# Will this change to a Trainium2 kernel pass its check?

The kernel runs 3 model parts in a row (pe, gru, lumina) on the 8 cores of one Trainium2 chip. It is written with Tile and Bass and kept as a source tree under src/, which a build step joins into one file. The check builds it, runs it in the instruction-level simulator with the race detector on, and compares the outputs with a reference. The source before the change passes.

## The change

~~~diff
--- a/src/pe/attention.py
+++ b/src/pe/attention.py
@@ -81,11 +81,11 @@
     v = nc.vector
     s.fm.wait(v, 5)
     s.fm.up(v.tensor_reduce(out=t["fm"][:, 5:6], in_=t["fm"][:, 0:5], axis=AX.X, op=ALU.min))
-    warm(nc, a, t, 5)
+    warm(nc, a, t, 7)
     s.fm.wait(nc.tensor, 6)
     s.ex.wait(nc.tensor, PER * len(BLOCKS))
     s.fl.up(nc.tensor.matmul(a.bank(0, 128, rows=slice(0, 1)), lhsT=t["fm"][:, 5:6], rhs=k.ident32[:, :], start=True, stop=True))
-    warm(nc, a, t, 4)
+    warm(nc, a, t, 6)
 def report(nc, a, t, s):
     v = nc.vector
     s.fl.wait(v, 1)
--- a/src/pe/back.py
+++ b/src/pe/back.py
@@ -42,7 +42,8 @@
         for own in "eg":
             ln_m.rstd(nc, t, k, s, own)
         s.pj.wait(nc.sync, 1)
-        tk["w_down"] = load.down(nc, t, ins, stream, 0) + tk["w_down"]
+        late = load.down(nc, t, ins, stream, 1)
+        tk["w_down"] = load.down(nc, t, ins, stream, 0) + late
         s.pj.wait(nc.sync, 3)
         tk |= l_load.projections(nc, t, ins, stream)
         close(nc, a, s, done, "dve act pe pool", [(s.mv, ["modv", 3])], most=s.h2)
--- a/src/pe/front.py
+++ b/src/pe/front.py
@@ -7,14 +7,14 @@
 def names(op, *numbers):
     return " ".join(f"{op}{n}" for n in numbers)
 LAST = attention.PER * len(attention.BLOCKS)
-PE = """H14 T0 H3 c0 c1 H3 T1 H3 c2 H3 T2 B K0 T3 Q0 c3 c4 c5 T4 x0 V0 T5 V1 T6 K1 T7 T8 y0 K2 T9 x1 k0 q0
+PE = """H14 T0 H4 c0 H3 T1 H3 c1 H2 T2 c2 B K0 T3 Q0 c3 T4 x0 V0 c4 T5 V1 c5 T6 K1 T7 T8 y0 K2 T9 x1 k0 q0
         x2 K3 V2a x3 V2b k1 k2 k3 s0 Q1a V3a s1 s2 w0 Q1b s3 w1 V3b y1 q1 s4 w2 V4 w3 s5 w4 s6 w5 Q2a s7 s8 w6 Q2b
         s9 w7 s10 w8 y2 s11 w9 s12 w10 q2 s13 w11
         """ + " ".join(f"s{n + 2} w{n}" for n in range(12, LAST - 2)) + f" w{LAST - 2} w{LAST - 1}"
-ACT = "T0 c0 c1 T1 c2 W T2 B K0 T3 Q0 c3 c4 c5 T4 V0 T5 V1 T6 K1 T7 T8 K2 T9 K3 V2 e0 e1 e2 Q1 e3 V3 e4 V4 e5 e6 e7 Q2 " + names("e", *range(8, LAST))
-DVE = """S0 G0 N0 S1 G1 S2 N1 G2 A W N2 S3 G3 S4 N3 G4 x0 S5 N4 G5 X0 S6 N5 G6 S7 N6 G7 S8 N7 G8 S9 N8 G9 y0 N9
-         x1 Y0 x2 X1 k0 x3 X2 q0 X3 Z0 k1 k2 k3 y1 q1 Y1 Z1 f0 d0 f1 y2 f2 Y2 Z2 q2 f3 d1 f4 f5 d2 f6 f7 d3 d4"""
-POOL = "R0 D0 D1 R1 D2 R2 D3 D4 R3 D5 R4 R5 R6 R7 R8 R9"
+ACT = "T0 c0 T1 c1 W T2 c2 B K0 T3 Q0 c3 T4 V0 c4 T5 V1 c5 T6 K1 T7 T8 K2 T9 K3 V2 e0 e1 e2 Q1 e3 V3 e4 V4 e5 e6 e7 Q2 " + names("e", *range(8, LAST))
+DVE = """S0 G0 N0 S1 G1 S2 N1 G2 A W N2 S3 G3 S4 N3 G4 S5 x0 N4 G5 S6 X0 N5 G6 S7 N6 G7 S8 N7 G8 S9 N8 G9 y0 x1 N9
+         Y0 x2 X1 k0 x3 X2 q0 X3 Z0 k1 k2 k3 y1 q1 Y1 Z1 f0 d0 f1 y2 f2 Y2 Z2 q2 f3 d1 f4 f5 d2 f6 f7 d3 d4"""
+POOL = "R0 D0 R1 D1 R2 D2 R3 D3 R4 D4 R5 D5 R6 R7 R8 R9"
 TURNS = Turns(pe=PE, act=ACT, dve=DVE)
 UNIT = {"K": 0, "Q": 1, "k": 0, "q": 1, "x": 0, "y": 1, "X": 0, "Y": 1}
 def section(tc, a, t, k, ins, stream):
@@ -104,17 +104,16 @@
         load.tables(nc, t, ins, stream, tk, nc.scalar, 1)
         tk.update(load.second(nc, t, s, ins, stream, tk))
         tk.update(l_load.modulation(nc, t, ins, stream))
-        tk.update(load.rows(nc, t, ins, stream))
         s.bz.up(nc.gpsimd.memset(t["bvrow"][:, :], 0.0))
         pool(POOL)
         pe(PE)
         act(ACT)
         dve(DVE)
         attention.report(nc, a, t, s)
-        s.vv.wait(nc.sync, 5)
-        s.ro.wait(nc.sync, 7)
+        s.pv.wait(nc.sync, 5)
+        s.pj.wait(nc.sync, 7)
         tk["w_mod"].append(l_load.w_mod(nc, t, ins, stream, 2))
-        tk["w_down"] = load.down(nc, t, ins, stream, 1)
+        tk.update(load.rows(nc, t, ins, stream))
         close(nc, a, s, done, "dve act pe pool", [(s.fg, ["flag", "send"])])
     return tk
 
--- a/src/pe/load.py
+++ b/src/pe/load.py
@@ -16,12 +16,13 @@
     k["gb"] = [stream.load(act, t["gb_a"][:, j, :], ins[name].rearrange("(p j) -> p j", j=8)) for j, name in enumerate(("pe_g_a", "pe_b_a"))]
     k["b"] = [stream.load(act, t["braw"][:, j, :], ins[name][:].partition_broadcast(1)) for j, name in enumerate(("pe_b_q", "pe_b_k", "pe_b_v"))]
     return k
-def own_rows(nc, t, ins, pid):
+def own_rows(nc, t, ins):
+    pid = nc.gpsimd.partition_id()
     g = ins["pe_x"][c.FIRST :, :].rearrange("(t s) d -> t s d", t=c.STEPS)
     for s in range(c.STEPS):
-        nc.sync.dma_start(out=t["xo_g"][16 * s : 16 * s + 16, :], in_=g[s, bass.ds(pid * 16, 16), :])
+        nc.gpsimd.dma_start(out=t["xo_g"][16 * s : 16 * s + 16, :], in_=g[s, bass.ds(pid * 16, 16), :])
     for n in range(2):
-        nc.sync.dma_start(out=t["xo_e"][64 * n : 64 * n + 64, :], in_=ins["pe_x"][bass.ds(pid * 64, 64), 512 * n : 512 * n + 512])
+        nc.gpsimd.dma_start(out=t["xo_e"][64 * n : 64 * n + 64, :], in_=ins["pe_x"][bass.ds(pid * 64, 64), 512 * n : 512 * n + 512])
 def tables(nc, t, ins, stream, tk, queue, j):
     tk["cs"] += rope.load(stream, queue, ins[("pe_cos", "pe_sin")[j]], t["csrow"], j, ((0, 4), (512, 4), (1024, 2)))
 def second(nc, t, s, ins, stream, tk):
--- a/src/schedule.py
+++ b/src/schedule.py
@@ -33,16 +33,15 @@
     def before_mix():
         tk = front.section(tc, a, t, k, ins, stream)
         tc.no_sync_barrier()
-        pid = nc.sync.partition_id()
-        load.own_rows(nc, t, ins, pid)
+        load.own_rows(nc, t, ins)
         attention_true_max.again(tc, a, t, k)
-        return tk, pid
-    tk, pid = exchange.scatter(tc, [(t["recv"][:, :, :], t["send"][:, :, :])], body=before_mix)
+        return tk
+    tk = exchange.scatter(tc, [(t["recv"][:, :, :], t["send"][:, :, :])], body=before_mix)
     back.section(tc, a, t, k, ins, stream, tk)
     every = mod.gather(tc, t)
     mlp_section.section(tc, a, t, k, ins, stream, tk, every)
     tc.no_sync_barrier()
-    pid_act = nc.scalar.partition_id()
+    pid, pid_act = nc.sync.partition_id(), nc.scalar.partition_id()
     y0, y1 = pe_out.buffers(nc), gru_out.buffer(nc)
     to_first(tc, pe_out.sends_g(t, y0[0]), [y0[0][:, :]], "y0")
     tc.no_sync_barrier()
~~~

## Review

The change reorders the turn lists of front.py, moves loads between sync queue positions and moves own_rows to gpsimd. Which files make up src, so that each side of these orders can be opened?

~~~text
$ wc -l src/*
     1 src/NAME
   206 src/build.py
    50 src/common/arena.py
    15 src/common/attend.py
    51 src/common/consts.py
    22 src/common/exchange.py
    18 src/common/first.py
    17 src/common/norm.py
     4 src/common/order.py
    13 src/common/rope.py
    45 src/common/sems.py
    23 src/common/stream.py
    15 src/common/turns.py
     4 src/common/warm.py
     4 src/gru/config.py
    60 src/gru/drive.py
    29 src/gru/load.py
    49 src/gru/out.py
    27 src/gru/plan.py
    79 src/gru/recur.py
    89 src/gru/section.py
    40 src/lumina/attention.py
    34 src/lumina/attention_true_max.py
    26 src/lumina/bound.py
     6 src/lumina/config.py
    36 src/lumina/fold.py
    41 src/lumina/ln.py
    44 src/lumina/load.py
    49 src/lumina/mlp.py
    41 src/lumina/mod.py
     9 src/lumina/out.py
    72 src/lumina/plan.py
    28 src/lumina/proj.py
    68 src/lumina/qkv.py
    87 src/lumina/sections.py
    20 src/lumina/tables.py
     8 src/main.py
    94 src/pe/attention.py
    50 src/pe/attention_true_max.py
    48 src/pe/back.py
     9 src/pe/config.py
   119 src/pe/front.py
    62 src/pe/ln_a.py
    88 src/pe/ln_m.py
    51 src/pe/load.py
    42 src/pe/mlp.py
    51 src/pe/mlp_section.py
    13 src/pe/out.py
    63 src/pe/plan.py
    40 src/pe/proj.py
   122 src/pe/qkv.py
    65 src/schedule.py
  2347 total
~~~

The listing gave 52 files with src/pe/front.py at 119 lines. What do POOL turns R and D run, and what stands on the sync queue in lines 81 to 119?

~~~text
$ cat -n src/pe/front.py | sed -n '80,119p'
80	            elif op == "Z":
81	                qkv.bound(nc, t, s, TURNS, i)
82	            elif op == "d":
83	                attention.divide(nc, a, t, k, s, i)
84	            elif op == "f":
85	                proj.fold_scale(nc, t, s, stream, tk, i)
86	            else:
87	                qkv.combine(nc, a, t, s, TURNS, m)
88	    def pool(order):
89	        for op, i, _ in steps(order):
90	            if op == "R":
91	                ln_a.rstd(nc, t, k, s, i)
92	            else:
93	                qkv.duplicate(nc, t, s, stream, tk, i)
94	    done = {}
95	    a.used.clear()
96	    attention_true_max.expect_to_skip(tc)
97	    with tc.tile_critical(name="pe_front", done=done):
98	        tk.update(l_load.cond(nc, t, ins, stream))
99	        tk.update(load.first(nc, t, ins, stream))
100	        load.tables(nc, t, ins, stream, tk, nc.gpsimd, 0)
101	        pe("H6 M")
102	        mod.silu(nc, a, t, s)
103	        nc.scalar.preload_act_table_set("natural_log_exp_and_others")
104	        load.tables(nc, t, ins, stream, tk, nc.scalar, 1)
105	        tk.update(load.second(nc, t, s, ins, stream, tk))
106	        tk.update(l_load.modulation(nc, t, ins, stream))
107	        tk.update(load.rows(nc, t, ins, stream))
108	        s.bz.up(nc.gpsimd.memset(t["bvrow"][:, :], 0.0))
109	        pool(POOL)
110	        pe(PE)
111	        act(ACT)
112	        dve(DVE)
113	        attention.report(nc, a, t, s)
114	        s.vv.wait(nc.sync, 5)
115	        s.ro.wait(nc.sync, 7)
116	        tk["w_mod"].append(l_load.w_mod(nc, t, ins, stream, 2))
117	        tk["w_down"] = load.down(nc, t, ins, stream, 1)
118	        close(nc, a, s, done, "dve act pe pool", [(s.fg, ["flag", "send"])])
119	    return tk
~~~

Lines 114 and 115 of front.py held the sync queue by s.vv 5 and s.ro 7. Which semaphores and tiles do table_block, store_block, project and combine in qkv.py wait on and raise, and at which counts?

~~~text
$ cat -n src/pe/qkv.py | sed -n '1,80p'
1	from concourse import mybir
2	from src.common import rope
3	from src.pe import config as c
4	AF = mybir.ActivationFunctionType
5	ALU = mybir.AluOpType
6	AX = mybir.AxisListType
7	OPS = ("KQ", "kq", "xy", "XY")
8	BANK = (2, 3, 2, 3, 7, 6, 2)
9	TURN_BANK = (4, 5, 4, 7, 5, 6, 7)
10	BEFORE = {2: ("XY", 0), 3: ("XY", 1), 6: ("XY", 2)}
11	TURN_BEFORE = {2: ("kq", 0), 4: ("kq", 1), 6: ("XY", 4), 3: ("kq", 6), 5: ("XY", 5)}
12	V_BANK = 6
13	def unit(m):
14	    name = "Q" if m % 2 else "K"
15	    return (0 if m % 2 else 1), *c.GROUPS[name][m // 2], name
16	def group(name, row):
17	    return 2 * max(g for g, (at, _) in enumerate(c.GROUPS[name]) if at <= row) + (name == "Q")
18	def count(turns, engine, ops, m):
19	    return turns(engine, ops, ops[m % 2], m // 2)
20	def duplicate(nc, t, s, stream, tk, x):
21	    stream.need(nc.gpsimd, tk["cs"][x])
22	    j, _, w, tile = block(x)
23	    for h in range(2):
24	        last = rope.duplicate(nc, t["csrow"], t["csdup"], slice(tile, tile + w), j, h)
25	    s.cd.up(last)
26	def block(x):
27	    return x // 3, *((0, 4, 0), (512, 4, 4), (1024, 2, 8))[x % 3]
28	def table_block(nc, a, t, k, s, x):
29	    j, at, w, tile = block(x)
30	    s.cd.wait(nc.tensor, x + 1)
31	    s.cs.wait(nc.tensor, x - 1)
32	    for n in range(w):
33	        last = nc.tensor.transpose(a.bank_bf(4 + x % 2, 128, at=128 * n), t["csdup"][:, j, tile + n, :], k.ident)
34	    s.ct.up(last)
35	def store_block(nc, a, t, s, x):
36	    j, at, w, _ = block(x)
37	    s.ct.wait(nc.scalar, x + 1)
38	    out = t[("cosT", "sinT")[j]][:, at : at + 128 * w].rearrange("q (p n) -> q p n", n=w)
39	    s.cs.up(nc.scalar.copy(out, a.bank_bf(4 + x % 2, 128 * w).rearrange("q (n p) -> q p n", n=w)))
40	def freed(nc, s, turns, by):
41	    if by:
42	        ops, m = by
43	        (s.nk if ops == "XY" else s.t1).wait(nc.tensor, count(turns, "dve", ops, m))
44	def project(nc, a, t, s, turns, m, part=""):
45	    col, at, n, _ = unit(m)
46	    s.ws.wait(nc.tensor, 8)
47	    s.ht.wait(nc.tensor, (at + n) // 128)
48	    freed(nc, s, turns, BEFORE.get(m))
49	    s.vv.wait(nc.tensor, 5 if m == 5 else 0)
50	    for ch in range(4 if part == "b" else 0, 4 if part == "a" else c.K):
51	        last = nc.tensor.matmul(a.bank(BANK[m], n), lhsT=t["wqkv"][:, col, ch, :], rhs=t["hT"][:, ch, at : at + n], start=ch == 0, stop=ch == c.K - 1, skip_group_check=True)
52	    if part != "a":
53	        s.pj.up(last)
54	def add_bias(nc, a, t, s, turns, m):
55	    col, at, n, _ = unit(m)
56	    s.be.wait(nc.scalar, 1)
57	    s.pj.wait(nc.scalar, count(turns, "pe", "KQ", m))
58	    s.qb.up(nc.scalar.activation(t["qk0"][:, col, at : at + n], a.bank(BANK[m], n), AF.Identity, bias=t["beff"][:, col : col + 1]))
59	def rotate(nc, a, t, k, s, turns, m):
60	    col, at, n, _ = unit(m)
61	    s.qb.wait(nc.tensor, count(turns, "act", "KQ", m))
62	    s.cs.wait(nc.tensor, 6)
63	    freed(nc, s, turns, TURN_BEFORE.get(m))
64	    s.rt.up(nc.tensor.matmul(a.bank(TURN_BANK[m], n), lhsT=k.rot, rhs=t["qk0"][:, col, at : at + n], start=True, stop=True, skip_group_check=True))
65	def combine(nc, a, t, s, turns, m):
66	    col, at, n, name = unit(m)
67	    cols, turn = slice(at, at + n), count(turns, "dve", "kq", m)
68	    q, tmp = t["qk0"][:, col, cols], t["rope_tmp"][:, turn % 2, 0:n]
69	    s.cs.wait(nc.vector, 6)
70	    s.ro.wait(nc.vector, turn - 2)
71	    s.rt.wait(nc.vector, count(turns, "pe", "kq", m))
72	    s.t1.up(nc.vector.tensor_tensor(out=tmp, in0=a.bank(TURN_BANK[m], n), in1=t["sinT"][:, cols], op=ALU.mult))
73	    s.qc.up(nc.vector.tensor_tensor(out=q, in0=q, in1=t["cosT"][:, cols], op=ALU.mult))
74	    s.qc.wait(nc.vector, turn)
75	    s.ro.up(nc.vector.tensor_tensor(out=t[name][:, cols], in0=q, in1=tmp, op=ALU.add))
76	MARGIN = 1 + 1 / 64
77	K_ALL, Q_UNITS, OTHER, BIAS, LARGER = 4, 5, 8, 11, 14
78	def square(nc, t, s, turns, m):
79	    col, at, n, _ = unit(m)
80	    q = t["qk0"][:, col, at : at + n]
~~~

The change edits own_rows and moves load.rows and load.down. Which tiles do rows, down, second, first and tables in src/pe/load.py write, on which queue and behind which waits?

~~~text
$ cat -n src/pe/load.py | sed -n '1,51p'
1	from concourse import bass
2	from src.common import rope
3	from src.pe import config as c
4	VECS = (("pe_g_m", 0, 8), ("pe_b_m", 8, 8), ("pe_b_up", 16, 32))
5	BC = ("pe_ls_a", "pe_ls_m", "pe_b_down")
6	def first(nc, t, ins, stream):
7	    k = {"w": [], "cs": []}
8	    sp, act = nc.sync, nc.scalar
9	    x = ins["pe_x"].rearrange("(n p) d -> p n d", p=128)
10	    weights = {1: (1, "pe_w_k"), 2: (0, "pe_w_q"), 3: (2, "pe_w_v")}
11	    for i in range(c.TILES):
12	        k["x", i] = stream.load(sp, t["x"][:, i, :], x[:, i, :])
13	        if i in weights:
14	            m, name = weights[i]
15	            k["w"].append(stream.load(sp, t["wraw"][:, m, :, :], ins[name].rearrange("(p j) n -> p j n", j=8)))
16	    k["gb"] = [stream.load(act, t["gb_a"][:, j, :], ins[name].rearrange("(p j) -> p j", j=8)) for j, name in enumerate(("pe_g_a", "pe_b_a"))]
17	    k["b"] = [stream.load(act, t["braw"][:, j, :], ins[name][:].partition_broadcast(1)) for j, name in enumerate(("pe_b_q", "pe_b_k", "pe_b_v"))]
18	    return k
19	def own_rows(nc, t, ins, pid):
20	    g = ins["pe_x"][c.FIRST :, :].rearrange("(t s) d -> t s d", t=c.STEPS)
21	    for s in range(c.STEPS):
22	        nc.sync.dma_start(out=t["xo_g"][16 * s : 16 * s + 16, :], in_=g[s, bass.ds(pid * 16, 16), :])
23	    for n in range(2):
24	        nc.sync.dma_start(out=t["xo_e"][64 * n : 64 * n + 64, :], in_=ins["pe_x"][bass.ds(pid * 64, 64), 512 * n : 512 * n + 512])
25	def tables(nc, t, ins, stream, tk, queue, j):
26	    tk["cs"] += rope.load(stream, queue, ins[("pe_cos", "pe_sin")[j]], t["csrow"], j, ((0, 4), (512, 4), (1024, 2)))
27	def second(nc, t, s, ins, stream, tk):
28	    k = {}
29	    for ticket in tk["w"] + tk["cs"] + tk["gb"] + tk["b"]:
30	        stream.need(nc.sync, ticket)
31	    k["vec"] = [stream.load(nc.sync, t["vrow"][row : row + n, :], ins[name].rearrange("(c p) -> c p", p=128)) for name, row, n in VECS]
32	    k["ls_a"] = row(nc, t, ins, stream, 0)
33	    w_o, w_up = (ins[n].rearrange("(c p) n -> p c n", p=128) for n in ("pe_w_o", "pe_w_up"))
34	    k["w_o"] = [stream.load(nc.sync, t["w_o"][:, 4 * m : 4 * m + 4, :], w_o[:, 4 * m : 4 * m + 4, :]) for m in range(2)]
35	    for half in range(2):
36	        k["w_up", half] = [stream.load(nc.sync, t[f"w_up{half}"][:, 2 * m : 2 * m + 2, :], w_up[:, 2 * m : 2 * m + 2, 2048 * half : 2048 * half + 2048]) for m in range(4)]
37	    k["b_o"] = stream.load(nc.sync, t["b_o"][:, :], ins["pe_b_o"][:].partition_broadcast(1))
38	    s.hr.wait(nc.sync, c.TILES)
39	    return k
40	def row(nc, t, ins, stream, j):
41	    return stream.load(nc.sync, t["bc_g"][:, j, :], ins[BC[j]][:].partition_broadcast(128))
42	def rows(nc, t, ins, stream):
43	    k = {"bc": [row(nc, t, ins, stream, j) for j in (1, 2)], "bc_e": []}
44	    for n in range(2):
45	        for ticket in k["bc"]:
46	            stream.need(nc.sync, ticket)
47	        k["bc_e"].append(stream.load(nc.sync, t["bc_e"][64 * n : 64 * n + 64, :, :], t["bc_g"][64 * n : 64 * n + 64, 1:3, 512 * n : 512 * n + 512]))
48	    return k
49	def down(nc, t, ins, stream, part):
50	    w = ins["pe_w_down"].rearrange("(c p) n -> p c n", p=128)
51	    return [stream.load(nc.sync, t["w_down"][:, 4 * m : 4 * m + 4, :], w[:, 4 * m : 4 * m + 4, :]) for m in range(4 * part, 4 * part + 4)]
~~~

The change shifts which load of w_down runs where in back.py. What does back.py wait for on the sync queue before load.down with parts 0 and 1, and what does it do with the tickets?

~~~text
$ cat -n src/pe/back.py | sed -n '1,48p'
1	from src.common.sems import Sems, close
2	from src.common.warm import warm
3	from src.lumina import load as l_load
4	from src.lumina import mod
5	from src.pe import ln_m, load, proj
6	def section(tc, a, t, k, ins, stream, tk):
7	    nc = tc.nc
8	    s = Sems(tc, "pb", own="h2 mv fin", pe="vt mb pj fm tr", act="vec xc", dve="pp st ag fi fo hr", pool="ve rs")
9	    done = {}
10	    a.used.clear()
11	    with tc.tile_critical(name="pe_back", done=done):
12	        mod.product(nc, a, t, s, stream, tk, range(12))
13	        mod.bias(nc, a, t, s, stream, tk)
14	        ln_m.vectors(nc, a, t, k, s, stream, tk)
15	        proj.seed(nc, a, t, k, s)
16	        proj.project(nc, a, t, s, "e")
17	        proj.project(nc, a, t, s, "g", 0)
18	        ln_m.fold_mix(nc, a, t, k, s)
19	        proj.project(nc, a, t, s, "g", 1)
20	        ln_m.transpose(nc, a, t, k, s, "e")
21	        warm(nc, a, t, 7, 6)
22	        ln_m.transpose(nc, a, t, k, s, "g")
23	        warm(nc, a, t, 4, 6)
24	        ln_m.store_vectors(nc, a, t, s)
25	        mod.store(nc, a, t, s)
26	        proj.keep(nc, a, t, s, "e")
27	        for n in range(2):
28	            proj.keep(nc, a, t, s, "g", n)
29	        for own in "eg":
30	            ln_m.store(nc, a, t, s, nc.scalar, own)
31	        proj.prepare(nc, t, s, stream, tk)
32	        ln_m.stats(nc, a, t, s, "e")
33	        ln_m.aggregate(nc, t, s, "e")
34	        ln_m.stats(nc, a, t, s, "g", 0)
35	        ln_m.fold_out(nc, a, t, s)
36	        ln_m.normalize(nc, t, s, "e")
37	        ln_m.stats(nc, a, t, s, "g", 1)
38	        ln_m.aggregate(nc, t, s, "g")
39	        ln_m.store(nc, a, t, s, nc.vector, "e")
40	        ln_m.normalize(nc, t, s, "g")
41	        ln_m.store(nc, a, t, s, nc.vector, "g")
42	        for own in "eg":
43	            ln_m.rstd(nc, t, k, s, own)
44	        s.pj.wait(nc.sync, 1)
45	        tk["w_down"] = load.down(nc, t, ins, stream, 0) + tk["w_down"]
46	        s.pj.wait(nc.sync, 3)
47	        tk |= l_load.projections(nc, t, ins, stream)
48	        close(nc, a, s, done, "dve act pe pool", [(s.mv, ["modv", 3])], most=s.h2)
~~~

The moved loads w_down part 1 and rows need their placement. Where does src/pe/plan.py place w_down, xo_g, xo_e, the row tiles and the tiles of the attention section, and which tiles overlap there?

~~~text
$ cat -n src/pe/plan.py | sed -n '1,63p'
1	from src.common.arena import BF, F32, I32
2	PLAN = {
3	    "x": ("A", 0, (128, 10, 1024), BF),
4	    "hT": ("A", 20480, (128, 8, 1280), BF),
5	    "wraw": ("A", 40960, (128, 3, 8, 128), BF),
6	    "wqkv": ("A", 47104, (128, 3, 8, 128), BF),
7	    "hrow0": ("A", 53248, (128, 1024), BF),
8	    "hrow1": ("A", 55296, (128, 1024), BF),
9	    "hrow2": ("D", 30720, (128, 1024), BF),
10	    "qk0": ("A", 57344, (128, 2, 1280), BF),
11	    "csrow": ("A", 62464, (128, 2, 10, 32), BF),
12	    "w_down": ("A", 0, (128, 32, 1024), BF),
13	    "w_up0": ("B", 0, (128, 8, 2048), BF),
14	    "w_up1": ("B", 32768, (128, 8, 2048), BF),
15	    "w_o": ("C", 0, (128, 8, 1024), BF),
16	    "vec": ("D", 3136, (128, 48), F32),
17	    "gain": ("D", 3328, (128, 8), F32),
18	    "gb_a": ("D", 3424, (128, 2, 8), BF),
19	    "mv": ("D", 3456, (128, 16, 2), F32),
20	    "rs": ("D", 3584, (128, 16), F32),
21	    "beff": ("D", 3648, (128, 4), F32),
22	    "raw": ("D", 3680, (128, 2, 12), F32),
23	    "ksm": ("D", 3360, (128, 16), F32),
24	    "fm": ("D", 3808, (128, 8), F32),
25	    "flag": ("D", 3840, (1, 1), I32),
26	    "fmx": ("D", 2912, (128, 2, 3), F32),
27	    "cosT": ("D", 4096, (128, 1280), BF),
28	    "sinT": ("D", 6656, (128, 1280), BF),
29	    "Q": ("D", 9216, (128, 1280), BF),
30	    "K": ("D", 11776, (128, 1280), BF),
31	    "csdup": ("D", 19456, (128, 2, 10, 128), BF),
32	    "V": ("D", 14336, (128, 10, 192), BF),
33	    "bvrow": ("D", 18176, (128, 128), BF),
34	    "braw": ("D", 28672, (1, 3, 128), BF),
35	    "sq0": ("D", 25600, (128, 512), BF),
36	    "sq1": ("D", 26624, (128, 512), BF),
37	    "rope_tmp": ("D", 32768, (128, 2, 512), BF),
38	    "PT": ("D", 19456, (128, 3, 1024), BF),
39	    "nmx": ("D", 27648, (128, 10, 2), BF),
40	    "nmT": ("D", 28160, (128, 256), BF),
41	    "rc": ("D", 30720, (128, 2, 256), F32),
42	    "cl": ("D", 61440, (128, 2, 256), F32),
43	    "send": ("D", 34816, (128, 8, 160), BF),
44	    "recv": ("D", 37376, (128, 8, 160), BF),
45	    "xo_g": ("D", 39936, (96, 1024), BF),
46	    "xo_e": ("D", 41984, (128, 512), BF),
47	    "bc_g": ("D", 43008, (128, 3, 1024), BF),
48	    "b_o": ("D", 49152, (1, 1024), BF),
49	    "bc_e": ("D", 53248, (128, 2, 512), BF),
50	    "xb_g": ("D", 55296, (96, 1024), F32),
51	    "xb_e": ("D", 59392, (128, 512), F32),
52	    "h2T": ("D", 61440, (128, 8, 160), BF),
53	    "ones": ("D", 64000, (128, 128), BF),
54	    "vrow": ("D", 64256, (48, 128), BF),
55	    "hid": ("D", 4096, (128, 32, 160), BF),
56	    "lb_o": ("D", 19456, (1, 1024), BF),
57	    "bb_g": ("D", 19456, (96, 1024), F32),
58	    "bb_e": ("D", 23552, (128, 512), F32),
59	    "h2_g": ("D", 25600, (96, 1024), BF),
60	    "h2_e": ("D", 27648, (128, 512), BF),
61	    "y_g": ("D", 28672, (96, 1024), BF),
62	    "y_e": ("D", 30720, (128, 512), BF),
63	}
~~~

plan.py places w_down at A 0 across x, hT, wraw, wqkv, hrow0, hrow1, qk0 and csrow. The warm calls before and after the matmul that raises s.fl grow from 5 to 7 and from 4 to 6. Which waits stand before them in lines 1 to 80 of src/pe/attention.py?

~~~text
$ cat -n src/pe/attention.py | sed -n '1,80p'
1	from concourse import mybir
2	from src.common import attend
3	from src.common.warm import warm
4	from src.pe import config as c
5	from src.pe.qkv import BIAS, count, group
6	AF = mybir.ActivationFunctionType
7	ALU = mybir.AluOpType
8	AX = mybir.AxisListType
9	BLOCKS = (0, 256, 512, 768, 1024)
10	Q, PER = 256, 5
11	FLOOR, UNSAFE = 2.0**-60, 2.0**-58
12	def head(h):
13	    return slice(64 * h, 64 * h + 64)
14	def pair_of(n):
15	    return (0, 4)[n % 2]
16	def scores(nc, a, t, s, turns, n):
17	    b = n // PER
18	    units = (group("Q", BLOCKS[b]), group("K", 256 * (n % PER)))
19	    s.ex.wait(nc.tensor, n - 1)
20	    s.ro.wait(nc.tensor, max(count(turns, "dve", "kq", m) for m in units))
21	    if n == 0:
22	        s.ht.wait(nc.tensor, 10)
23	    if n == 1:
24	        s.t1.wait(nc.tensor, max(count(turns, "dve", "kq", m) for m in (2, 4)))
25	    q = slice(BLOCKS[b], BLOCKS[b] + Q)
26	    for kt in range(2):
27	        j = 2 * (n % PER) + kt
28	        for h in range(2):
29	            last = nc.tensor.matmul(a.bank(pair_of(n) + h, Q, at=Q * kt), lhsT=t["K"][head(h), 128 * j : 128 * j + 128], rhs=t["Q"][head(h), q], start=True, stop=True, skip_group_check=True)
30	    s.st2.up(last)
31	def exponentials(nc, a, t, s, n):
32	    u = group("Q", BLOCKS[n // PER]) // 2
33	    s.bd.wait(nc.scalar, u + 1)
34	    s.st2.wait(nc.scalar, n + 1)
35	    s.po.wait(nc.scalar, n - 2)
36	    s.ex.up(nc.scalar.activation(t["PT"][:, n % 3, :], a.bank(pair_of(n), 1024), AF.Exp, bias=t["ksm"][:, BIAS + u : BIAS + u + 1], scale=c.SCALE))
37	def weigh(nc, a, t, s, turns, n):
38	    b = n // PER
39	    s.ex.wait(nc.tensor, n + 1)
40	    if n % PER == 0:
41	        s.nd.wait(nc.tensor, 2 * b - 2)
42	    if n in (0, PER):
43	        s.nk.wait(nc.tensor, count(turns, "dve", "XY", 6 if n == 0 else 3))
44	    s.vv.wait(nc.tensor, min(n + 1, 5))
45	    for kt in range(2):
46	        j = 2 * (n % PER) + kt
47	        for h in range(2):
48	            last = nc.tensor.matmul(a.bank(2 + b % 2, Q, at=Q * h), lhsT=t["V"][:, j, 64 * h : 64 * h + 128], rhs=t["PT"][:, n % 3, 512 * h + Q * kt : 512 * h + Q * kt + Q],
49	                                    start=j == 0 and h == 0, stop=j == c.TILES - 1, skip_group_check=True)
50	    s.po.up(last)
51	def slots(t, b, h):
52	    at = BLOCKS[b]
53	    if at < c.FIRST:
54	        return t["send"][head(h), at // 64 : at // 64 + 4, c.G :], lambda x: x.rearrange("p (r i) -> p r i", r=4)
55	    step = (at - c.FIRST) // 128
56	    out = t["send"][head(h), :, 0 : c.G].rearrange("p r (t i) -> p t r i", t=6)[:, step : step + 2, :, :]
57	    return out, lambda x: x.rearrange("p (t r i) -> p t r i", t=2, r=8)
58	def divide(nc, a, t, k, s, b):
59	    v, bank, last = nc.vector, 2 + b % 2, b + 1 == len(BLOCKS)
60	    s.po.wait(v, PER * b + PER)
61	    cl, rc = t["cl"][:, b % 2, :], t["rc"][:, b % 2, :]
62	    for h in range(2):
63	        s.cl.up(v.tensor_scalar(cl[head(h)], a.bank(bank, Q, rows=head(1 - h), at=Q * h), FLOOR, None, ALU.max))
64	    s.cl.wait(v, 2 * b + 2)
65	    s.fm.up(v.tensor_reduce(out=t["fm"][:, b : b + 1], in_=cl, axis=AX.X, op=ALU.min))
66	    if last:
67	        s.cl.wait(nc.scalar, 2 * b + 2)
68	        s.rc.wait(nc.scalar, b - 1)
69	        s.nd.wait(nc.scalar, 2 * b - 2)
70	        s.ln.wait(nc.scalar, s.ln.up(attend.log_sums(nc, cl, rc)))
71	        s.ln.up(attend.inverse(nc, rc))
72	        cross_minimum(nc, a, t, k, s)
73	        s.ln.wait(v, 2)
74	    else:
75	        s.rc.up(v.reciprocal(rc, cl))
76	        s.rc.wait(v, b + 1)
77	    for h in range(2):
78	        out, cut = slots(t, b, h)
79	        s.nd.up(attend.weigh(nc, out, cut(a.bank(bank, Q, rows=head(h), at=Q * h)), cut(rc[head(h)])))
80	def cross_minimum(nc, a, t, k, s):
~~~

mod.product in back.py runs range(12) over w_mod. Which tickets and banks does src/lumina/mod.py use?

~~~text
$ cat -n src/lumina/mod.py | sed -n '1,41p'
1	from concourse import mybir
2	from src.common import exchange
3	from src.common.arena import F32
4	from src.lumina import config as c
5	AF = mybir.ActivationFunctionType
6	ALU = mybir.AluOpType
7	def turn_cond(nc, a, t, k, s, stream, tk):
8	    stream.need(nc.tensor, tk["cond"])
9	    s.qt.up(nc.tensor.transpose(a.bank_bf(6, 12), t["lvrow"][:, :], k.ident[0:12, 0:12]))
10	def silu(nc, a, t, s):
11	    s.qt.wait(nc.scalar, 1)
12	    s.qs.up(nc.scalar.activation(t["condb"][:, :], a.bank_bf(6, 12), AF.Silu))
13	def product(nc, a, t, s, stream, tk, chunks):
14	    for ch in chunks:
15	        stream.need(nc.tensor, tk["w_mod"][ch // 4])
16	        for n in range(3):
17	            last = nc.tensor.matmul(a.bank(7, c.W, rows=slice(32 * n, 32 * n + 1)), lhsT=t["condb"][:, ch : ch + 1], rhs=t["w_mod"][:, ch, c.W * n : c.W * n + c.W], start=ch == 0, stop=False)
18	def bias(nc, a, t, s, stream, tk):
19	    for n in range(3):
20	        row = slice(32 * n, 32 * n + 1)
21	        stream.need(nc.tensor, tk["b_mod"][n])
22	        last = nc.tensor.matmul(a.bank(7, c.W, rows=row), lhsT=t["ones"][row, 0:1], rhs=t["bmod"][row, :], start=False, stop=True)
23	    s.mb.up(last)
24	def store(nc, a, t, s):
25	    s.mb.wait(nc.scalar, 1)
26	    for n in range(3):
27	        row = slice(32 * n, 32 * n + 1)
28	        s.mv.up(nc.scalar.copy(t["modv"][row, :], a.bank(7, c.W, rows=row)))
29	def gather(tc, t):
30	    every = tc.nc.dram_tensor("mod_all", [8, 3, c.W], F32)
31	    exchange.gather(tc, every[:, :, :], t["modv"][0:65:32, :], "R p f -> S R p f")
32	    return every[:, :, :]
33	def columns(nc, a, t, k, s, stream, ticket):
34	    stream.need(nc.tensor, ticket)
35	    s.mt.up(nc.tensor.transpose(a.bank(0, 72), t["modrow"][:, :], k.ident32[0:72, 0:72]))
36	def store_columns(nc, a, t, s):
37	    s.mt.wait(nc.vector, 1)
38	    ps = a.bank(0, 72)
39	    nc.vector.tensor_copy(t["modT"][:, :], ps)
40	    nc.vector.tensor_copy(t["modb"][:, :], ps)
41	    s.mc.up(nc.vector.tensor_scalar(t["scaleT"][:, :], ps, 1.0, None, ALU.add))
~~~

back.py waits on the sync queue for pb.pj 1 before w_down. Which matmul raises pb.pj, and which waits of src/pe/proj.py precede it on the tensor engine?

~~~text
$ cat -n src/pe/proj.py | sed -n '1,40p'
1	from concourse import mybir
2	from src.pe import config as c
3	ALU = mybir.AluOpType
4	OWN = {"g": 96, "e": 128}
5	def bc(t, own, name):
6	    i = ("ls_m", "b_down").index(name)
7	    return t["bc_" + own][0 : OWN[own], i + 1 if own == "g" else i, :]
8	def place(a, own, n=0):
9	    return a.bank(n, rows=slice(0, 96)) if own == "g" else a.bank(2)
10	def fold_scale(nc, t, s, stream, tk, ch):
11	    stream.need(nc.vector, tk["ls_a"])
12	    stream.need(nc.vector, tk["w_o"][ch // 4])
13	    s.wo.up(nc.vector.tensor_tensor(out=t["w_o"][:, ch, :], in0=t["w_o"][:, ch, :], in1=t["bc_g"][:, 0, :], op=ALU.mult))
14	def prepare(nc, t, s, stream, tk):
15	    for ticket in (tk["b_o"], tk["ls_a"]):
16	        stream.need(nc.vector, ticket)
17	    s.pp.up(nc.vector.tensor_tensor(out=t["lb_o"][:, :], in0=t["bc_g"][0:1, 0, :], in1=t["b_o"][:, :], op=ALU.mult))
18	def seed(nc, a, t, k, s):
19	    pe = nc.tensor
20	    s.pp.wait(pe, 1)
21	    for own, n in (("e", 0), ("g", 0), ("g", 1)):
22	        m, cols = OWN[own], slice(512 * n, 512 * n + 512)
23	        pe.matmul(place(a, own, n), lhsT=k.ident[0:m, 0:m], rhs=t["xo_" + own][:, cols], start=True, stop=False, skip_group_check=True)
24	        if own == "g":
25	            pe.matmul(place(a, own, n), lhsT=t["ones"][0:1, 0:96], rhs=t["lb_o"][:, cols], start=False, stop=False, skip_group_check=True)
26	        else:
27	            for f in range(2):
28	                pe.matmul(a.bank(2, rows=slice(64 * f, 64 * f + 64)), lhsT=t["ones"][0:1, 0:64], rhs=t["lb_o"][:, 512 * f : 512 * f + 512], start=False, stop=False, skip_group_check=True)
29	def project(nc, a, t, s, own, n=0):
30	    for ch in range(8):
31	        if own == "g":
32	            last = nc.tensor.matmul(place(a, own, n), lhsT=t["recv"][:, ch, 0 : c.G], rhs=t["w_o"][:, ch, 512 * n : 512 * n + 512], start=False, stop=ch == 7, skip_group_check=True)
33	        else:
34	            for f in range(2):
35	                last = nc.tensor.matmul(a.bank(2, rows=slice(64 * f, 64 * f + 64)), lhsT=t["recv"][:, ch, c.G :], rhs=t["w_o"][:, ch, 512 * f : 512 * f + 512], start=False, stop=ch == 7, skip_group_check=True)
36	    s.pj.up(last)
37	READY = {("e", 0): 1, ("g", 0): 2, ("g", 1): 3}
38	def keep(nc, a, t, s, own, n=0):
39	    s.st.wait(nc.scalar, READY[own, n])
40	    s.xc.up(nc.scalar.copy(t["xb_" + own][:, 512 * n : 512 * n + 512], place(a, own, n)))
~~~

proj.seed reads xo_g and xo_e without a ticket, and pb.pj comes after recv is read. Where are the tiles bc_g and bc_e read, and which lines wait for tickets bc and bc_e?

~~~text
$ grep -rnE 'bc\(|"bc|bc_|"ls"|tk\.(values|items|get|pop)|stream\.need\(' src
src/pe/proj.py:5:def bc(t, own, name):
src/pe/proj.py:7:    return t["bc_" + own][0 : OWN[own], i + 1 if own == "g" else i, :]
src/pe/proj.py:11:    stream.need(nc.vector, tk["ls_a"])
src/pe/proj.py:12:    stream.need(nc.vector, tk["w_o"][ch // 4])
src/pe/proj.py:13:    s.wo.up(nc.vector.tensor_tensor(out=t["w_o"][:, ch, :], in0=t["w_o"][:, ch, :], in1=t["bc_g"][:, 0, :], op=ALU.mult))
src/pe/proj.py:16:        stream.need(nc.vector, ticket)
src/pe/proj.py:17:    s.pp.up(nc.vector.tensor_tensor(out=t["lb_o"][:, :], in0=t["bc_g"][0:1, 0, :], in1=t["b_o"][:, :], op=ALU.mult))
src/pe/mlp.py:15:            stream.need(pe, ticket)
src/pe/mlp.py:27:        stream.need(nc.tensor, tk["w_down"][m // 4])
src/pe/mlp.py:40:    s.fy.up(nc.vector.tensor_tensor(out=tmp, in0=a.bank(2 + n if own == "g" else 6, rows=rows), in1=bc(t, own, "ls_m")[:, cols], op=ALU.mult))
src/pe/plan.py:47:    "bc_g": ("D", 43008, (128, 3, 1024), BF),
src/pe/plan.py:49:    "bc_e": ("D", 53248, (128, 2, 512), BF),
src/pe/ln_m.py:11:        stream.need(nc.tensor, ticket)
src/pe/ln_m.py:84:        s.bb.up(nc.vector.tensor_tensor(out=t["bb_" + own][:, :], in0=bc(t, own, "ls_m"), in1=bc(t, own, "b_down"), op=ALU.mult))
src/pe/ln_a.py:7:    stream.need(nc.vector, tk["gb"][0])
src/pe/ln_a.py:12:        stream.need(pe, ticket)
src/pe/ln_a.py:30:        stream.need(eng, ticket)
src/pe/ln_a.py:38:    stream.need(nc.vector, tk["x", i])
src/pe/load.py:30:        stream.need(nc.sync, ticket)
src/pe/load.py:41:    return stream.load(nc.sync, t["bc_g"][:, j, :], ins[BC[j]][:].partition_broadcast(128))
src/pe/load.py:43:    k = {"bc": [row(nc, t, ins, stream, j) for j in (1, 2)], "bc_e": []}
src/pe/load.py:45:        for ticket in k["bc"]:
src/pe/load.py:46:            stream.need(nc.sync, ticket)
src/pe/load.py:47:        k["bc_e"].append(stream.load(nc.sync, t["bc_e"][64 * n : 64 * n + 64, :, :], t["bc_g"][64 * n : 64 * n + 64, 1:3, 512 * n : 512 * n + 512]))
src/pe/qkv.py:21:    stream.need(nc.gpsimd, tk["cs"][x])
src/gru/drive.py:23:            stream.need(pe, ticket)
src/gru/drive.py:45:        stream.need(pe, ticket)
src/gru/drive.py:53:        stream.need(nc.tensor, ticket)
src/gru/recur.py:10:            stream.need(pe, ticket)
src/gru/section.py:57:            stream.need(nc.vector, ticket)
src/gru/out.py:9:        stream.need(nc.tensor, ticket)
src/gru/out.py:27:        stream.need(pool, ticket)
src/lumina/proj.py:10:        stream.need(nc.tensor, ticket)
src/lumina/proj.py:22:        stream.need(v, ticket)
src/lumina/tables.py:4:        stream.need(nc.gpsimd, ticket)
src/lumina/mlp.py:9:            stream.need(nc.tensor, ticket)
src/lumina/mlp.py:27:        stream.need(nc.tensor, ticket)
src/lumina/bound.py:10:        stream.need(v, ticket)
src/lumina/mod.py:8:    stream.need(nc.tensor, tk["cond"])
src/lumina/mod.py:15:        stream.need(nc.tensor, tk["w_mod"][ch // 4])
(45 lines in all)
~~~

Which waits stand in ln_m.py, and which of them wait for the bc loads?

~~~text
$ cat -n src/pe/ln_m.py | sed -n '1,80p'
1	from concourse import mybir
2	from src.common import norm
3	from src.pe import config as c
4	from src.pe.proj import OWN, READY, bc, place
5	AF = mybir.ActivationFunctionType
6	ALU = mybir.AluOpType
7	SLOT = {"g": 10, "e": 11}
8	ORDER = {"e": 1, "g": 2}
9	def vectors(nc, a, t, k, s, stream, tk):
10	    for ticket in tk["vec"]:
11	        stream.need(nc.tensor, ticket)
12	    s.vt.up(nc.tensor.transpose(a.bank_bf(3, 48, at=64), t["vrow"][:, :], k.ident[0:48, 0:48]))
13	def store_vectors(nc, a, t, s):
14	    s.vt.wait(nc.scalar, 1)
15	    s.vec.up(nc.scalar.copy(t["vec"][:, :], a.bank_bf(3, 48, at=64)))
16	def mv(t, own):
17	    return t["mv"][0 : OWN[own], SLOT[own], :]
18	def rs(t, own):
19	    return t["rs"][0 : OWN[own], SLOT[own] : SLOT[own] + 1]
20	def stats(nc, a, t, s, own, n=0):
21	    s.pj.wait(nc.vector, READY[own, n])
22	    raw = t["raw"][0 : OWN[own], SLOT[own] - 10, 6 * n : 6 * n + 6]
23	    s.st.up(nc.vector.bn_stats(out=raw, in_=place(a, own, n)))
24	def aggregate(nc, t, s, own):
25	    parts = 2 if own == "g" else 1
26	    s.st.wait(nc.vector, READY[own, parts - 1])
27	    s.ag.up(nc.vector.bn_aggr(out=mv(t, own), in_=t["raw"][0 : OWN[own], SLOT[own] - 10, 0 : 6 * parts]))
28	    if own == "e":
29	        s.ag.wait(nc.vector, 1)
30	        s.fi.up(norm.fold_in(nc, mv(t, "e")))
31	def fold_mix(nc, a, t, k, s):
32	    s.fi.wait(nc.tensor, 1)
33	    s.vec.wait(nc.tensor, 1)
34	    s.fm.up(norm.fold_mix(nc, a.bank(3, 2), k.mix2, mv(t, "e")))
35	def fold_out(nc, a, t, s):
36	    s.fm.wait(nc.vector, 1)
37	    s.fo.up(nc.vector.tensor_copy(mv(t, "e"), a.bank(3, 2)))
38	    s.fo.wait(nc.vector, 1)
39	    s.fo.up(norm.fold_out(nc, mv(t, "e")))
40	def rstd(nc, t, k, s, own):
41	    if own == "g":
42	        s.ag.wait(nc.gpsimd, 2)
43	    else:
44	        s.fo.wait(nc.gpsimd, 2)
45	    s.rs.up(norm.rstd(nc, mv(t, own)[:, 1:2], rs(t, own), k.mhalf[0 : OWN[own], 0:1], c.EPS, s.ve, 1.0 if own == "g" else -1.0))
46	def normalize(nc, t, s, own):
47	    s.rs.wait(nc.vector, ORDER[own])
48	    s.xc.wait(nc.vector, 1 if own == "e" else 3)
49	    s.hr.up(norm.normalize(nc, t["h2_" + own][:, :], t["xb_" + own][:, :], mv(t, own)[:, 0:1], rs(t, own)))
50	def transpose(nc, a, t, k, s, own):
51	    h = t["h2_" + own]
52	    s.hr.wait(nc.tensor, ORDER[own])
53	    if own == "g":
54	        for ch in range(c.K):
55	            ps = a.bank_bf(4 + ch // 5, 96, at=128 * (ch % 5))
56	            last = nc.tensor.transpose(ps, h[:, 128 * ch : 128 * ch + 128], k.ident[0:96, 0:96])
57	            if ch in (4, 7):
58	                s.tr.up(last)
59	    else:
60	        s.fo.wait(nc.tensor, 1)
61	        for j in range(4):
62	            last = nc.tensor.transpose(a.bank_bf(3 - j // 2, 128, at=128 * (j % 2)), h[:, 128 * j : 128 * j + 128], k.ident)
63	            if j % 2:
64	                s.tr.up(last)
65	def scale(nc, t, s, eng, ch, out, ps):
66	    g, b = t["vec"][:, ch : ch + 1], t["vec"][:, 8 + ch : 9 + ch]
67	    if eng is nc.scalar:
68	        s.h2.up(eng.activation(out, ps, AF.Identity, bias=b, scale=g))
69	    else:
70	        s.h2.up(eng.tensor_scalar(out, ps, g, b, ALU.mult, ALU.add))
71	def store(nc, a, t, s, eng, own):
72	    on_act = eng is nc.scalar
73	    s.vec.wait(eng, 1)
74	    s.tr.wait(eng, 2 * ORDER[own] if on_act else 2 * ORDER[own] - 1)
75	    if own == "g":
76	        for ch in range(5, 8) if on_act else range(5):
77	            scale(nc, t, s, eng, ch, t["h2T"][:, ch, 0:96], a.bank_bf(4 + ch // 5, 96, at=128 * (ch % 5)))
78	    else:
79	        for j in range(2, 4) if on_act else range(2):
80	            for f in range(2):
~~~

The stream.need lines show no reader of tickets bc or bc_e outside rows itself, where sync waits for bc alone. ln_m.py was printed to line 80, and the read of bc is line 84. Which waits stand in lines 80 to 88 before that read on the vector engine?

~~~text
$ cat -n src/pe/ln_m.py | sed -n '80,88p'
80	            for f in range(2):
81	                scale(nc, t, s, eng, 4 * f + j, t["h2T"][:, 4 * f + j, 96:160], a.bank_bf(3 - j // 2, 64, at=128 * (j % 2) + 64 * f))
82	def prepare(nc, t, s):
83	    for own in "ge":
84	        s.bb.up(nc.vector.tensor_tensor(out=t["bb_" + own][:, :], in0=bc(t, own, "ls_m"), in1=bc(t, own, "b_down"), op=ALU.mult))
85	def residual(nc, t, s):
86	    s.bb.wait(nc.vector, 2)
87	    for own in "ge":
88	        s.xm.up(nc.vector.tensor_tensor(out=t["xb_" + own][:, :], in0=t["xb_" + own][:, :], in1=t["bb_" + own][:, :], op=ALU.add))
~~~

prepare itself holds no wait before line 84, so an order for rows would have to come from elsewhere. The w_mod part 2 ticket, awaited by mod.product, now precedes rows on the sync queue. No line of prepare shows any later sync completion awaited before ln_m.py line 84. Does the check report that read of bc_g or bc_e as a data race?

## Verdict

1. The change reorders turns, moves rows behind w_mod part 2, moves w_down part 1 into back, and puts own_rows on gpsimd.
2. w_down part 1 now waits for pb.pj 1. PE waited for ro and vv in scores and weigh before that. The point of w_down part 1 is closed.
3. Row tiles: ln_m.prepare, line 84, reads bc_g rows 1 and 2 and bc_e without a wait or ticket. The grep of stream.need showed sync alone waiting for bc, and no reader waiting for bc_e. Front's close names dve, act, pe and pool, not sync.
4. Before, w_mod part 2 and own_rows followed rows on sync. mod.product waits for that ticket, and Tile likely waits for xo_g before proj.seed, so PE, pb.pj and DVE stats carried the order on.
5. Now w_mod part 2 precedes rows and own_rows left sync. No line read lets DVE learn of rows. This weighs most: likely a data race at line 84.
6. Open: gpsimd DMAs beside the exchange, and whether Tile adds a wait there.

Forecast: data race.

## The check

~~~text
tile_stack_pe_gru_lumina.py: 50 modules, 2192 lines
E   concourse.bass_interp.WorkerRaceCondition: Worker process crashed during simulation: 1 (exit code 1), 2 (exit code 1), 3 (exit code 1), 4 (exit code 1), 5 (exit code 1), 6 (exit code 1), 7 (exit code 1), 8 (exit code 1)
E   Worker 1 raised bass_rust.RaceCondition: Single-core race (core 0)
E   READ(timed_kernel/bc_g_150) without proper synchronization with prior op WRITE(timed_kernel/bc_g_150) that updates load_SP_10 to 48, but this READ only waited on load_SP_10 >= 32. The prior op is SDMA packets on HWDGE queue of SP (qSPDynamicHW) engines 0,1,2,3,4,5,6,7,8,9,10,11,12,13,14,15 (#34 on engine 0).
E   Prior Instruction I-1461 :  SP DMACopy wait:S[load_SP_10]>=32 out=[dt.bfloat16@timed_kernel/bc_g_150_set+1024:[[3072, 128], [1, 1024]]] in=[dt.bfloat16@pe_ls_m_set:[[0, 128], [1, 1024]]] queue=qSPDynamicHW mode=Copy oob_is_err=True cce_op=AluOpType.bypass single_packet=False ant_dge_precooked=True  update:S[load_SP_10]+=16 layer=timed_kernel
E   Current Instruction I-2818 : DVE TensorTensor out=[dt.float32@timed_kernel/bb_g_160_set:[[1024, 96], [1, 1024]]] in=[dt.bfloat16@timed_kernel/bc_g_150_set+1024:[[3072, 96], [1, 1024]], dt.bfloat16@timed_kernel/bc_g_150_set+2048:[[3072, 96], [1, 1024]]] op=AluOpType.mult  update:S[dve_8]++1 layer=timed_kernel
E   Prior WRITE AP: PhysicalAccessPattern(ap=[[3072, 128], [1, 1024]], offset=1024, dtype=dt.bfloat16, dynamic_ap_info=None, memref='timed_kernel/bc_g_150', memsetref='timed_kernel/bc_g_150_set', shape_register=None, bass_ap=None)
E   Current READ AP: PhysicalAccessPattern(ap=[[3072, 96], [1, 1024]], offset=1024, dtype=dt.bfloat16, dynamic_ap_info=None, memref='timed_kernel/bc_g_150', memsetref='timed_kernel/bc_g_150_set', shape_register=None, bass_ap=None)
E   Shadow view of prior WRITE:653
E   Shadow view of current READ:922
E   Prior Instruction Traceback:
E     File "test_sim_stack_pe_gru_lumina.py", line 1161, in test_tile_stack_pe_gru_lumina
E       _rtest()
E     File "test_sim_stack_pe_gru_lumina.py", line 867, in test_tile_stack_pe_gru_lumina
E       _ret = tile_stack_pe_gru_lumina_kernel(tc, ins, outs)
E     File "src/main.py:8, in tile_stack_pe_gru_lumina_kernel
E       schedule__run(tc, ins, outs)
E     File "src/schedule.py:39, in schedule__run
E       tk = common_exchange__scatter(tc, [(t["recv"][:, :, :], t["send"][:, :, :])], body=before_mix)
E     File "src/common/exchange.py:6, in common_exchange__scatter
E       made = body()
E     File "src/schedule.py:34, in before_mix
E       tk = pe_front__section(tc, a, t, k, ins, stream)
E     File "src/pe/front.py:116, in pe_front__section
E       tk.update(pe_load__rows(nc, t, ins, stream))
E     File "src/pe/load.py:44, in pe_load__rows
E       k = {"bc": [pe_load__row(nc, t, ins, stream, j) for j in (1, 2)], "bc_e": []}
E     File "src/pe/load.py:42, in pe_load__row
E       return stream.load(nc.sync, t["bc_g"][:, j, :], ins[pe_load__BC[j]][:].partition_broadcast(128))
E     File "src/common/stream.py:15, in load
E       queue.dma_start(out=out, in_=in_).then_inc(sem, 16)
E   Current Instruction Traceback:
E     File "test_sim_stack_pe_gru_lumina.py", line 1161, in test_tile_stack_pe_gru_lumina
E       _rtest()
E     File "test_sim_stack_pe_gru_lumina.py", line 867, in test_tile_stack_pe_gru_lumina
E       _ret = tile_stack_pe_gru_lumina_kernel(tc, ins, outs)
E     File "src/main.py:8, in tile_stack_pe_gru_lumina_kernel
E       schedule__run(tc, ins, outs)
E     File "src/schedule.py:42, in schedule__run
E       pe_mlp_section__section(tc, a, t, k, ins, stream, tk, every)
E     File "src/pe/mlp_section.py:40, in pe_mlp_section__section
...
E     File "src/pe/ln_m.py:84, in pe_ln_m__prepare
E       s.bb.up(nc.vector.tensor_tensor(out=t["bb_" + own][:, :], in0=pe_proj__bc(t, own, "ls_m"), in1=pe_proj__bc(t, own, "b_down"), op=pe_ln_m__ALU.mult))
E   caused by RuntimeError: in instruction I-2818: OpDebugInfo(OpDebugInfoData { op_name: None, tensorizer_id: None, filename: Some("tile_stack_pe_gru_lumina.py"), lineno: Some(1662), bass_funcname: Some("pe_ln_m__prepare"), kernel_name: Some("test_tile_stack_pe_gru_lumina:timed_kernel"), 
E   (The other workers' errors are in this exception's `raised`, and on stderr.)
1 failed
~~~

## Finding the cause

The run names the DVE read at ln_m.py line 84 of bc_g, written by rows and counted on load_SP_10 to 48, while the reader had only seen 32. A wait there is one possible repair. Where is prepare defined and called, so that tickets can be passed to each caller?

~~~text
$ grep -rnE 'prepare\(' src
src/pe/proj.py:14:def prepare(nc, t, s, stream, tk):
src/pe/ln_m.py:82:def prepare(nc, t, s):
src/pe/mlp_section.py:40:        ln_m.prepare(nc, t, s)
src/pe/back.py:31:        proj.prepare(nc, t, s, stream, tk)
~~~

The other workers also crashed, so which race conditions does check.log name, and with which tensors and counts?

~~~text
$ grep -rnE 'without proper synchronization|RaceCondition|Semaphore.*[Rr]ace|Deadlock' check.log
34:bass_rust.RaceCondition: Single-core race (core 6)
102:bass_rust.RaceCondition: Single-core race (core 2)
170:bass_rust.RaceCondition: Single-core race (core 0)
238:bass_rust.RaceCondition: Single-core race (core 4)
306:bass_rust.RaceCondition: Single-core race (core 1)
374:bass_rust.RaceCondition: Single-core race (core 3)
442:bass_rust.RaceCondition: Single-core race (core 7)
510:bass_rust.RaceCondition: Single-core race (core 5)
574:E   concourse.bass_interp.WorkerRaceCondition: Worker process crashed during simulation: 1 (exit code 1), 2 (exit code 1), 3 (exit code 1), 4 (exit code 1), 5 (exit code 1), 6 (exit code 1), 7 (exit code 1), 8 (exit code 1)
575:E   Worker 1 raised bass_rust.RaceCondition: Single-core race (core 0)
576:E   READ(timed_kernel/bc_g_150) without proper synchronization with prior op WRITE(timed_kernel/bc_g_150) that updates load_SP_10 to 48, but this READ only waited on load_SP_10 >= 32. The prior op is SDMA packets on HWDGE queue of SP (qSPDynamicHW) engines 0,1,2,3,4,5,6,7,8,9,10,11,12,13,14,15 (#34 on engine 0).
~~~

The printed lines name one tensor, bc_g, for worker 1; whether further reads are exposed is open. Which other reads in src/pe/mlp.py use bc_g and bc_e, and on which engine?

~~~text
$ cat -n src/pe/mlp.py | sed -n '1,42p'
1	from concourse import mybir
2	from src.pe import config as c
3	from src.pe.proj import OWN, bc
4	AF = mybir.ActivationFunctionType
5	ALU = mybir.AluOpType
6	M = c.HIDDEN // 128
7	UP_BANKS = (0, 1, 4, 5)
8	LATE = 16
9	ORDER = tuple(range(LATE, M)) + tuple(range(LATE))
10	def up(nc, a, t, s, stream, tk, m):
11	    pe = nc.tensor
12	    half, at = m // 16, 128 * (m % 16)
13	    if m % 16 == 0:
14	        for ticket in tk["w_up", half]:
15	            stream.need(pe, ticket)
16	    s.ge.wait(pe, m - 3)
17	    ps = a.bank(UP_BANKS[m % 4], 160)
18	    for ch in range(c.K):
19	        last = pe.matmul(ps, lhsT=t[f"w_up{half}"][:, ch, at : at + 128], rhs=t["h2T"][:, ch, :], start=ch == 0, stop=ch == c.K - 1)
20	    s.up.up(last)
21	def gelu(nc, a, t, s, m):
22	    s.up.wait(nc.scalar, m + 1)
23	    s.ge.up(nc.scalar.activation(t["hid"][:, m, :], a.bank(UP_BANKS[m % 4], 160), AF.Gelu_apprx_tanh, bias=t["vec"][:, 16 + m : 17 + m]))
24	def down_g(nc, a, t, s, stream, tk, n):
25	    for i, m in enumerate(ORDER):
26	        s.ge.wait(nc.tensor, m + 1)
27	        stream.need(nc.tensor, tk["w_down"][m // 4])
28	        last = nc.tensor.matmul(a.bank(2 + n, rows=slice(0, 96)), lhsT=t["hid"][:, m, 0:96], rhs=t["w_down"][:, m, 512 * n : 512 * n + 512], start=i == 0, stop=i == M - 1)
29	    s.dn.up(last)
30	def down_e(nc, a, t, i):
31	    for n in range(2):
32	        last = nc.tensor.matmul(a.bank(6, rows=slice(64 * n, 64 * n + 64)), lhsT=t["hid"][:, i, 96:160], rhs=t["w_down"][:, i, 512 * n : 512 * n + 512], start=i == 0, stop=i == M - 1)
33	    return last
34	def finish(nc, a, t, s, own, n=0):
35	    rows, cols = slice(0, OWN[own]), slice(512 * n, 512 * n + 512)
36	    if own == "g":
37	        s.dn.wait(nc.vector, n + 1)
38	        s.xm.wait(nc.vector, 2)
39	    tmp = t["bb_" + own][:, cols]
40	    s.fy.up(nc.vector.tensor_tensor(out=tmp, in0=a.bank(2 + n if own == "g" else 6, rows=rows), in1=bc(t, own, "ls_m")[:, cols], op=ALU.mult))
41	    s.fy.wait(nc.vector, s.fy.count())
42	    s.y.up(nc.vector.tensor_tensor(out=t["y_" + own][:, cols], in0=t["xb_" + own][:, cols], in1=tmp, op=ALU.add))
~~~

The read in mlp.py, line 40, stands on the vector engine. What follows prepare in mlp_section.py to the section's end, and what does close list there?

~~~text
$ cat -n src/pe/mlp_section.py | sed -n '36,51p'
36	        for m in range(mlp.M):
37	            mlp.gelu(nc, a, t, s, m)
38	        tables.duplicate(nc, t, s, stream, tk)
39	        s.gm.up(nc.vector.memset(t["gh0"][:, :], 0.0))
40	        ln_m.prepare(nc, t, s)
41	        ln_m.residual(nc, t, s)
42	        bound.squares(nc, t, s, stream, tk)
43	        tables.store(nc, a, t, s)
44	        mod.store_columns(nc, a, t, s)
45	        fold.projections(nc, t, s, stream, tk)
46	        drive.selectors(nc, t, k, s)
47	        mlp.finish(nc, a, t, s, "g", 0)
48	        fold.store(nc, a, t, s)
49	        bound.store(nc, a, t, s)
50	        mlp.finish(nc, a, t, s, "g", 1)
51	        close(nc, a, s, done, "dve act pe pool", [(s.ge, ["hid", 2]), (s.y, ["y_g"])], [every])
~~~

prepare in ln_m.py has one call, mlp_section.py line 40, and check.log shows a RaceCondition for all eight cores, with bc_g and load_SP_10 at 48 named for worker 1. After prepare the vector engine itself reads the row tiles again in finish. Does a wait for the row tickets ahead of line 84 end the race and leave nothing else exposed?

The DVE tensor_tensor in ln_m.py line 84 reads bc_g while the row load of load.py line 44, counted by load_SP_10 up to 48, was not awaited up to 48 by the vector engine; the reader had seen 32. prepare holds no wait; outside rows, where sync awaits bc before it loads bc_e from bc_g, no line printed awaits tickets bc or bc_e. The order was likely borrowed: w_mod part 2 followed rows on the sync queue and mod.product awaits its ticket, and the own rows also followed there. The change moved tk.update(load.rows(...)) behind w_mod part 2 in front.py and own_rows to gpsimd in load.py, so neither of the two follows rows on sync any more. Awaiting the tickets bc and bc_e in prepare on the vector engine orders the reads directly, and bc_e needs it as much as bc_g.

~~~diff
--- a/src/pe/ln_m.py
+++ b/src/pe/ln_m.py
@@ -79,7 +79,9 @@
         for j in range(2, 4) if on_act else range(2):
             for f in range(2):
                 scale(nc, t, s, eng, 4 * f + j, t["h2T"][:, 4 * f + j, 96:160], a.bank_bf(3 - j // 2, 64, at=128 * (j % 2) + 64 * f))
-def prepare(nc, t, s):
+def prepare(nc, t, s, stream, tk):
+    for ticket in tk["bc"] + tk["bc_e"]:
+        stream.need(nc.vector, ticket)
     for own in "ge":
         s.bb.up(nc.vector.tensor_tensor(out=t["bb_" + own][:, :], in0=bc(t, own, "ls_m"), in1=bc(t, own, "b_down"), op=ALU.mult))
 def residual(nc, t, s):
--- a/src/pe/mlp_section.py
+++ b/src/pe/mlp_section.py
@@ -37,7 +37,7 @@
             mlp.gelu(nc, a, t, s, m)
         tables.duplicate(nc, t, s, stream, tk)
         s.gm.up(nc.vector.memset(t["gh0"][:, :], 0.0))
-        ln_m.prepare(nc, t, s)
+        ln_m.prepare(nc, t, s, stream, tk)
         ln_m.residual(nc, t, s)
         bound.squares(nc, t, s, stream, tk)
         tables.store(nc, a, t, s)
~~~

The check likely passes. The vector engine awaits load_SP_10 at 48 and the other three row tickets before line 84; those loads are issued in the front section, so the wait cannot close a cycle, and the later read in finish follows on the same engine.

~~~text
tile_stack_pe_gru_lumina.py: 50 modules, 2194 lines
Relative error of output 0 in the simulator: 3.136e-03
Relative error of output 1 in the simulator: 4.563e-03
Relative error of output 2 in the simulator: 5.006e-03
1 passed
~~~

The fix was run again with one part left out at a time (lines of the changed kernel):
- src/pe/ln_m.py:82: needed; without it: E   TypeError: pe_ln_m__prepare() takes 3 positional arguments but 5 were given
- src/pe/mlp_section.py:40: needed; without it: E   TypeError: pe_ln_m__prepare() missing 2 required positional arguments: 'stream' and 'tk'

## Why

In src/pe/ln_m.py line 84, prepare reads bc_g and bc_e on the vector engine, with no wait in prepare itself. The change moved rows behind w_mod part 2 on the sync queue and own_rows from sync to gpsimd. The failing run reports a RaceCondition: the bc_g load raises load_SP_10 to 48, the read had waited only for 32. With the bc and bc_e tickets awaited in prepare, the check passed. The runs do not isolate which move removed the order, nor whether bc_e needed its wait, since the printed message names bc_g.

In these runs, the read without a ticket wait held while w_mod part 2 and the own rows followed rows on sync, failed once neither did, and held again when the vector engine awaited the row tickets.

Read before the verdict: src/pe/front.py:80-119, src/pe/qkv.py:1-80, src/pe/load.py:1-51, src/pe/back.py:1-48, src/pe/plan.py:1-63, src/pe/attention.py:1-80, src/lumina/mod.py:1-41, src/pe/proj.py:1-40, src/pe/ln_m.py:1-80, src/pe/ln_m.py:80-88.
